# Will this change to a Trainium2 kernel pass its check?

The kernel runs 3 model parts in a row (ditxl, bertb, codegen350) on the 8 cores of one Trainium2 chip. It is written with Tile and Bass and kept as a source tree under src/, which a build step joins into one file. The check builds it, runs it in the instruction-level simulator with the race detector on, and compares the outputs with a reference. The source before the change passes.

## The change

~~~diff
--- a/src/bertb/config.py
+++ b/src/bertb/config.py
@@ -9,5 +9,5 @@
 B_V, B_O, G_A, B_A, B_DOWN, G_M, B_M, B_Q, B_K = 0, 6, 12, 18, 24, 30, 36, 42, 44
 C_GA, C_BA, C_UP, C_DOWN, ROWS = 46, 54, 62, 66, 74
 BROWS, WQKV, WO = 18, 20, 23
-WUP, WDN = (25, 26, 27, 28), (30, 31, 32, 33)
+WUP, WDN = (25, 26, 27, 28), (29, 30, 31, 32)
 
--- a/src/codegen350/config.py
+++ b/src/codegen350/config.py
@@ -5,5 +5,5 @@
 EPS = 1e-5
 PIECE = 24
 GROUP = 8
-KEYS = (34, 35, 24, 29)
+KEYS = (34, 35, 24, 33)
 
--- a/src/ditxl/down.py
+++ b/src/ditxl/down.py
@@ -2,7 +2,7 @@
 from src.common.kernel import ALU
 from src.common.stream import RING
 from src.ditxl import config as c
-BANKS = ((0, 4, 5), (1, 2, 3))
+BANKS = ((0, 4, 5), (2, 3, 1))
 SUM_BANKS = ((6, 7, 6), (1, 2, 1))
 def down(k, u, first, last_chunk):
     t, s, pe, dve = k.t, k.s, k.pe, k.dve
--- a/src/schedule.py
+++ b/src/schedule.py
@@ -75,21 +75,25 @@
     up.gelu(k, 1, 2, 3), up.gelu(k, 1, 3, 1), up.gelu(k, 1, 4, 2)
     ff.up(k), ff.residual(k)
     k.act.preload_act_table_set("natural_log_exp_and_others")
-    keys.turns(k, 3, (6, 7))
+    down.down(k, 1, 0, 1)
+    k.pe.wait_ge(k.s.bu_act, 2)
+    down.down(k, 1, 1, 2)
     ff.down(k)
-    keys.turned(k, k.pe, 5)
     ff.ln_start(k)
-    down.down(k, 1, 0, 2)
+    k.pe.wait_ge(k.s.dn_dve, 11)
+    keys.turns(k, 3, (0, 3))
     ff.ln_end(k)
     cqkv.hand_over(k)
     k.pool.wait_ge(k.s.x_hand_c, exchange.RECV)
+    keys.turned(k, k.pe, 5)
     out.rows(k, 0)
     down.down(k, 1, 2, 7)
     rot.rotation(k, 5)
     k.pe.wait_ge(k.s.bd_act, 5)
     k.pe.wait_ge(k.s.ro_act, 1)
     keys.turns(k, 5, (6, 7, 0))
-    bout.rows(k, 3)
+    k.pe.wait_ge(k.s.cr_dve, rot.COLUMNS)
+    bout.rows(k, 5)
     keys.turned(k, k.pe, 8)
     down.residual(k, 1)
 def codegen350(k):
@@ -97,14 +101,16 @@
     down.down(k, 1, 7, 8)
     cqkv.ln_end(k)
     k.pe.wait_ge(k.s.cl_act, 2)
-    keys.turns(k, 8, (6, 7, 1))
+    k.pe.wait_ge(k.s.dn_dve, 16)
+    keys.turns(k, 8, (6, 7, 2))
+    k.pe.wait_ge(k.s.br_act, 1)
     k.pe.wait_ge(k.s.cr_dve, rot.ROT)
     k.pe.wait_ge(k.s.ro_act, 2)
     keys.turned(k, k.pe, 11)
     cqkv.products(k)
-    k.pe.wait_ge(k.s.br_act, 1)
+    keys.turns(k, 11, (6,))
+    k.pe.wait_ge(k.s.cq_dve, 3)
     down.down(k, 1, 8, 9)
-    keys.turns(k, 11, (6,))
 def codegen350_scores(k):
     k.act.preload_act_table(ACT.Gelu_apprx_tanh)
     k.pe.wait_ge(k.s.dn_dve, 18)
--- a/src/stream_order.py
+++ b/src/stream_order.py
@@ -18,11 +18,11 @@
     b.up(k, 2)
     wait(s.x_hand1, RECV)
     wait(s.op_pe, 10)
-    b.up(k, 3), g.keys(k, 3), b.down(k, 0)
+    b.up(k, 3), b.down(k, 0), b.down(k, 1)
     wait(s.x_bmix, RECV)
-    b.down(k, 1), b.down(k, 2)
+    b.down(k, 2)
     wait(s.rd_pe, 3)
-    b.down(k, 3), g.keys(k, 0)
+    b.down(k, 3), g.keys(k, 3), g.keys(k, 0)
     wait(s.bo_pe, 3)
     g.qkv(k)
     wait(s.up_pe, 10)
~~~

## Review

The diff moves the down-projection calls and key turns in src/schedule.py. This look starts from that hunk: in which order do the engines get their work around lines 50 to 125, and what stands ahead of the moved calls?

~~~text
$ cat -n src/schedule.py | sed -n '48,127p'
48	    down.residual(k, 0)
49	    down.down(k, 0, 0, 6)
50	    down.down(k, 0, 6, 9)
51	    down.total(k, 0, 0), bqkv.hand_over(k, 0)
52	    down.total(k, 0, 1), bqkv.hand_over(k, 1)
53	    for m in range(2):
54	        up.late(k, m, m + 1), up.gelu(k, 1, m, m + 1)
55	    k.act.preload_act_table_set("natural_log_exp_and_others")
56	def bertb(k):
57	    bqkv.products(k), bqkv.empty(k)
58	    bheads.run(k, lambda: (down.total(k, 0, 2), boproj.residual(k)))
59	    boproj.send_mix(k, 8)
60	    up.late(k, 2, 3)
61	    k.pe.wait_ge(k.s.up_act, 6)
62	    up.late(k, 3, 1)
63	    k.pe.wait_ge(k.s.at_mix, 8)
64	    keys.turns(k, 0, (0, 4, 5))
65	    keys.turned(k, k.pe, 3)
66	    boproj.project(k)
67	    k.pe.wait_ge(k.s.up_act, 7)
68	    up.late(k, 4, 2, 0, 4)
69	    boproj.ln_start(k)
70	    up.late(k, 4, 2, 4)
71	    boproj.ln_end(k)
72	    warm(k, 0, 6)
73	    rot.ranks(k), rot.masks(k)
74	    k.act.preload_act_table(ACT.Gelu_apprx_tanh)
75	    up.gelu(k, 1, 2, 3), up.gelu(k, 1, 3, 1), up.gelu(k, 1, 4, 2)
76	    ff.up(k), ff.residual(k)
77	    k.act.preload_act_table_set("natural_log_exp_and_others")
78	    keys.turns(k, 3, (6, 7))
79	    ff.down(k)
80	    keys.turned(k, k.pe, 5)
81	    ff.ln_start(k)
82	    down.down(k, 1, 0, 2)
83	    ff.ln_end(k)
84	    cqkv.hand_over(k)
85	    k.pool.wait_ge(k.s.x_hand_c, exchange.RECV)
86	    out.rows(k, 0)
87	    down.down(k, 1, 2, 7)
88	    rot.rotation(k, 5)
89	    k.pe.wait_ge(k.s.bd_act, 5)
90	    k.pe.wait_ge(k.s.ro_act, 1)
91	    keys.turns(k, 5, (6, 7, 0))
92	    bout.rows(k, 3)
93	    keys.turned(k, k.pe, 8)
94	    down.residual(k, 1)
95	def codegen350(k):
96	    cqkv.ln_start(k)
97	    down.down(k, 1, 7, 8)
98	    cqkv.ln_end(k)
99	    k.pe.wait_ge(k.s.cl_act, 2)
100	    keys.turns(k, 8, (6, 7, 1))
101	    k.pe.wait_ge(k.s.cr_dve, rot.ROT)
102	    k.pe.wait_ge(k.s.ro_act, 2)
103	    keys.turned(k, k.pe, 11)
104	    cqkv.products(k)
105	    k.pe.wait_ge(k.s.br_act, 1)
106	    down.down(k, 1, 8, 9)
107	    keys.turns(k, 11, (6,))
108	def codegen350_scores(k):
109	    k.act.preload_act_table(ACT.Gelu_apprx_tanh)
110	    k.pe.wait_ge(k.s.dn_dve, 18)
111	    cff.up(k, 0, 2)
112	    keys.turned(k, k.pe, 12)
113	    scores.scores(k)
114	    cff.up(k, 2, 4), cff.gelu(k)
115	    k.act.preload_act_table_set("natural_log_exp_and_others")
116	    k.pe.wait_ge(k.s.cq_dve, 4)
117	    for p in range(3):
118	        down.total(k, 1, p)
119	    out.rows(k, 1)
120	def codegen350_end(k):
121	    scores.maximum(k)
122	    scores.exps(k)
123	    cff.share_start(k)
124	    cff.share_down(k, 0)
125	    k.pe.wait_ge(k.s.ro_act, 4)
126	    scores.values(k)
127	    cff.share_down(k, 1)
~~~

The order is printed: the old code ran down.down for slab 1 after keys.turns and ff.down. This look follows BANKS in the src/ditxl/down.py hunk: which banks, counts and waits does down.down use per piece, and what does dn_dve count?

~~~text
$ cat -n src/ditxl/down.py | sed -n '1,75p'
1	from src.common import exchange
2	from src.common.kernel import ALU
3	from src.common.stream import RING
4	from src.ditxl import config as c
5	BANKS = ((0, 4, 5), (1, 2, 3))
6	SUM_BANKS = ((6, 7, 6), (1, 2, 1))
7	def down(k, u, first, last_chunk):
8	    t, s, pe, dve = k.t, k.s, k.pe, k.dve
9	    if first == 0:
10	        if u == 0:
11	            for i in (c.WDN, c.WDN + 1):
12	                pe.wait_ge(k.ring[i % RING], 16 * (i // RING + 1))
13	            pe.wait_ge(s.op_act, 12)
14	        else:
15	            dve.wait_ge(s.sent_ff, 3 * exchange.SENT)
16	    for m in range(first, last_chunk):
17	        if m >= 3:
18	            pe.wait_ge(s.dn_dve, 9 * u + m - 2)
19	        ps = k.bank(BANKS[u][m % 3])[:, :384]
20	        for j, n in enumerate(c.CHUNKS):
21	            if m == 0:
22	                pe.wait_ge(s.up_act, 5 * u + j + 1)
23	            mm = pe.matmul(ps, t.d_wdn[:n, j, 128 * m : 128 * m + 128], t.d_hid[:n, j, :], start=j == 0, stop=j == 4)
24	        mm.then_inc(s.dn_pe, 1)
25	        dve.wait_ge(s.dn_pe, 9 * u + m + 1)
26	        dve.tensor_copy(t.d_part[:, :, m, :], ps.rearrange("p (s l) -> p s l", s=8)).then_inc(s.dn_dve, 1)
27	        if m % 3 == 2:
28	            p = m // 3
29	            k.pool.wait_ge(s.dn_dve, 9 * u + m + 1)
30	            f = slice(m - 2, m + 1)
31	            exchange.scatter(k, (t.d_pr0, t.d_pr1)[u][:, :, f, :], t.d_part[:, :, f, :], getattr(s, f"x_ff_{u}{p}"), "R p S m l -> S p R m l", s.sent_ff)
32	def residual(k, u):
33	    t, dve = k.t, k.dve
34	    dve.tensor_tensor(t.d_r[:, u], t.d_r[:, u], t.d_mbd[:].unsqueeze(2).to_broadcast([128, c.KC, c.L]), ALU.add).then_inc(k.s.rd_dve, 1)
35	def total(k, u, p):
36	    t, s, pe, dve = k.t, k.s, k.pe, k.dve
37	    ps = k.bank(SUM_BANKS[u][p])[:, : 3 * c.L]
38	    f = slice(3 * p, 3 * p + 3)
39	    pe.wait_ge(getattr(s, f"x_ff_{u}{p}"), exchange.RECV)
40	    if u == 0:
41	        pe.wait_ge(s.up_act, 5)
42	    else:
43	        pe.wait_ge(s.dn_dve, 18)
44	    if p == 2:
45	        pe.wait_ge(s.rd_dve, 10 * u + 4)
46	    for r in range(8):
47	        mm = pe.matmul(ps, t.ident[:], (t.d_pr0, t.d_pr1)[u][:, r, f, :], start=r == 0, stop=r == 7)
48	    mm.then_inc(s.rd_pe, 1)
49	    dve.wait_ge(s.rd_pe, 3 * u + p + 1)
50	    if p == 0:
51	        dve.wait_ge(s.rd_dve, 10 * u + 1)
52	    for m in range(3):
53	        j = 3 * p + m
54	        dve.scalar_tensor_tensor(t.d_y[:, u, j, :], ps[:, c.L * m : c.L * m + c.L], t.d_mod[:, 3, j : j + 1], t.d_r[:, u, j, :], ALU.mult, ALU.add).then_inc(s.rd_dve, 1)
~~~

down.down at lines 20-23 writes its bank from j=0 after up_act 5*u+1 alone; for slab 1 that is 6, and the new BANKS gives bank 2 to m=0. From src/schedule.py lines 68-75, up.late and up.gelu use bank 2 for m=4: which counts and waits guard it in src/ditxl/up.py?

~~~text
$ cat -n src/ditxl/up.py | sed -n '1,60p'
1	from src.common import exchange
2	from src.common.kernel import ACT
3	from src.common.stream import RING
4	from src.ditxl import config as c
5	BANKS = (1, 2, 3, 6, 7)
6	def up(k, p):
7	    t, s, pe = k.t, k.s, k.pe
8	    if p == 0:
9	        pe.wait_ge(k.ring[c.WUP % RING], 16 * (c.WUP // RING + 1))
10	    pe.wait_ge(getattr(s, f"x_h2_0{p}"), exchange.RECV)
11	    for m, n in enumerate(c.CHUNKS):
12	        for j in range(3 * p, 3 * p + 3):
13	            last = pe.matmul(k.bank(BANKS[m])[:n, :384], t.d_wup[:, j, 128 * m : 128 * m + n], t.d_h2a0[:, :, j, :], start=j == 0, stop=j == c.KC - 1)
14	        if p == c.PIECES - 1:
15	            last.then_inc(s.up_pe, 1)
16	    if p == c.PIECES - 1:
17	        for m in range(5):
18	            gelu(k, 0, m, BANKS[m])
19	def gelu(k, u, m, bank):
20	    t, s, act, n = k.t, k.s, k.act, c.CHUNKS[m]
21	    act.wait_ge(s.up_pe, 5 * u + m + 1)
22	    act.activation(t.d_hid[:n, m, :], k.bank(bank)[:n, :384], ACT.Gelu_apprx_tanh, bias=t.d_cols[:n, c.B_UP + m : c.B_UP + m + 1]).then_inc(s.up_act, 1)
23	def late(k, m, bank, first=0, last_chunk=c.KC):
24	    t, s, pe, n = k.t, k.s, k.pe, c.CHUNKS[m]
25	    if m == 0:
26	        for p in range(c.PIECES):
27	            pe.wait_ge(getattr(s, f"x_h2_1{p}"), exchange.RECV)
28	        k.act.wait_ge(s.dn_pe, 9)
29	    for j in range(first, last_chunk):
30	        last = pe.matmul(k.bank(bank)[:n, :384], t.d_wup[:, j, 128 * m : 128 * m + n], t.d_h2a1[:, :, j, :], start=j == 0, stop=j == c.KC - 1)
31	    if last_chunk == c.KC:
32	        last.then_inc(s.up_pe, 1)
~~~

The lines of src/schedule.py show ff.up between up.gelu and the moved down.down. This look asks in which file ff is, and which lines use bu_act, bd_act and dn_dve; bu_act and dn_dve are among the semaphores of the added waits, bd_act stands in an unchanged wait.

~~~text
$ grep -rnE 'bu_act|bd_act|dn_dve|import.*\bff\b|k\.bank\(' src
src/ditxl/down.py:18:            pe.wait_ge(s.dn_dve, 9 * u + m - 2)
src/ditxl/down.py:19:        ps = k.bank(BANKS[u][m % 3])[:, :384]
src/ditxl/down.py:26:        dve.tensor_copy(t.d_part[:, :, m, :], ps.rearrange("p (s l) -> p s l", s=8)).then_inc(s.dn_dve, 1)
src/ditxl/down.py:29:            k.pool.wait_ge(s.dn_dve, 9 * u + m + 1)
src/ditxl/down.py:37:    ps = k.bank(SUM_BANKS[u][p])[:, : 3 * c.L]
src/ditxl/down.py:43:        pe.wait_ge(s.dn_dve, 18)
src/ditxl/columns.py:7:    ps = k.bank(bank, dt=BF)[:, : c.M1]
src/ditxl/columns.py:15:    ps = k.bank(bank, dt=BF)[:, : c.ROWS]
src/ditxl/mod.py:10:    ps = k.bank(bank, dt=BF)[:, :2]
src/ditxl/mod.py:50:        last = pe.matmul(k.bank(bank)[:, :n], every[:, r, :], t.ident_f[:n, :n], start=r == 0, stop=r == 7)
src/ditxl/mod.py:53:    t, ps = k.t, k.bank(bank)
src/ditxl/mod.py:62:    ps = k.bank(bank)
src/ditxl/mod.py:80:    sums(k, k.bank(bank), k.t.d_wm2, range(c.M2), c.WM2)
src/ditxl/mod.py:82:    rest(k, k.bank(bank), k.t.d_wm2b, c.M2, c.WM2 + 1, k.t.d_m2, 4)
src/ditxl/mod.py:86:    rows(k, k.bank(bank), c.M2, t.d_m2, t.d_m2r, 4, 7)
src/ditxl/mod.py:94:    dve.tensor_add(t.d_mod[:].rearrange("p m f -> p (m f)"), k.bank(bank)[:, : c.M2], t.d_bm[:]).then_inc(s.md_dve, 1)
src/ditxl/own.py:9:    ps = k.bank(bank, dt=BF)[:, : c.KC * 2 * c.L].rearrange("p (f h l) -> p f h l", h=2, l=c.L)
src/ditxl/up.py:13:            last = pe.matmul(k.bank(BANKS[m])[:n, :384], t.d_wup[:, j, 128 * m : 128 * m + n], t.d_h2a0[:, :, j, :], start=j == 0, stop=j == c.KC - 1)
src/ditxl/up.py:22:    act.activation(t.d_hid[:n, m, :], k.bank(bank)[:n, :384], ACT.Gelu_apprx_tanh, bias=t.d_cols[:n, c.B_UP + m : c.B_UP + m + 1]).then_inc(s.up_act, 1)
src/ditxl/up.py:30:        last = pe.matmul(k.bank(bank)[:n, :384], t.d_wup[:, j, 128 * m : 128 * m + n], t.d_h2a1[:, :, j, :], start=j == 0, stop=j == c.KC - 1)
src/ditxl/qkv.py:23:            last = pe.matmul(k.bank(TILE_BANK[n])[:, :288], t.d_hT[:, j, 128 * n : 128 * n + 128], t.d_wqkv[:, 0:2, j, :], start=j == 0, stop=j == c.KC - 1)
src/ditxl/qkv.py:29:        src = k.bank(TILE_BANK[n])[:, :288]
src/ditxl/qkv.py:35:    ps = k.bank(V_BANK[u])
src/ditxl/qkv.py:50:        ps = k.bank(TURN_BANK[h][i], 2)
src/ditxl/qkv.py:59:    ps, bias = k.bank(TURN_BANK[h][i], 2)[: c.E, : c.T], t.d_cols[: c.E, at : at + 1]
src/ditxl/out.py:9:        ps = k.bank(b, dt=BF)[: c.L, :]
src/ditxl/ln1.py:16:    slot, xh = k.bank(3 * (j % 2), 3), t.d_xh[:, j % 3, :]
src/ditxl/ln1.py:22:    slot = k.bank(3 * (j % 2), 3)[:, : 128 * c.KC].rearrange("p (f n) -> p f n", n=128)
src/ditxl/oproj.py:18:    ps = k.bank(TURN[u], dt=BF)[:, : c.KC * c.L].rearrange("p (f l) -> p f l", l=c.L)
src/ditxl/oproj.py:32:        out = k.bank(GROUP[u][g])
src/schedule.py:2:from src.bertb import ff, qkv as bqkv
src/schedule.py:6:from src.codegen350 import ff as cff
src/schedule.py:89:    k.pe.wait_ge(k.s.bd_act, 5)
src/schedule.py:110:    k.pe.wait_ge(k.s.dn_dve, 18)
src/common/warm.py:4:        k.pe.matmul(k.bank(bank), k.t.ident[:], rhs, start=True, stop=True)
src/common/norm_t.py:15:    ps = k.bank(m.banks[0])[:, : m.tokens]
src/common/norm_t.py:23:    ps = k.bank(m.banks[0])[:, : m.tokens].unsqueeze(1).to_broadcast(shape)
src/common/norm_t.py:30:    ps = k.bank(m.banks[1])[:, : m.tokens]
src/common/attn.py:8:    return k.bank(a.slots[r % 3], 2 if a.n > 4 else 1)
src/common/attn.py:85:    o = k.bank(a.o_banks[h])
(79 lines in all)
~~~

up.py lines 19-22 show gelu(k,1,4,2) reads bank 2 on ACT and makes up_act 10; down.down m=0 writes bank 2 after up_act 6. The open question from src/schedule.py line 76: does ff.up in src/bertb/ff.py hold PE until that ACT read, and what do bu_act and ff.down order?

~~~text
$ cat -n src/bertb/ff.py | sed -n '1,75p'
1	from src.common.kernel import ACT, ALU
2	from src.common.norm_t import Norm, affine, center, copies, mean_pe, scaled, variance
3	from src.common.stream import RING
4	from src.bertb import config as c
5	UP, DOWN, STATS = (0, 3, 1), (4, 5), (6, 7)
6	PER = c.HC // 3
7	def up(k):
8	    t, s, pe, act = k.t, k.s, k.pe, k.act
9	    pe.wait_ge(s.rows_u, 16)
10	    at = lambda q, i: k.bank(UP[q])[:, c.L * i : c.L * i + c.L]
11	    for q in range(3):
12	        if q:
13	            pe.wait_ge(s.up_act, 7 + q)
14	        for i in range(PER):
15	            m = PER * q + i
16	            pe.matmul(at(q, i), t.b_up[:], t.ident[: c.HC, m : m + 1].to_broadcast([c.HC, c.L]), start=i == 0, stop=False, skip_group_check=True)
17	    for q in range(3):
18	        for i in range(PER):
19	            m = PER * q + i
20	            if m % 6 == 0:
21	                n = c.WUP[m // 6]
22	                w = (t.b_wup0, t.b_wup1, t.b_wup2, t.b_wup3)[m // 6]
23	                pe.wait_ge(k.ring[n % RING], 16 * (n // RING + 1))
24	            for j in range(c.KC):
25	                if m == 0:
26	                    pe.wait_ge(s.bo_dve, 7 + j)
27	                last = pe.matmul(at(q, i), w[:, j, 128 * (m % 6) : 128 * (m % 6) + 128], t.b_x1[:, j, :], start=False, stop=j == c.KC - 1, skip_group_check=True)
28	        last.then_inc(s.bu_pe, 1)
29	        act.wait_ge(s.bu_pe, q + 1)
30	        act.activation(t.b_hid[:, PER * q : PER * q + PER, :], k.bank(UP[q])[:, : PER * c.L].rearrange("p (m l) -> p m l", l=c.L), ACT.Gelu_apprx_tanh).then_inc(s.bu_act, 1)
31	def residual(k):
32	    t, s, dve = k.t, k.s, k.dve
33	    dve.wait_ge(s.bo_dve, 12)
34	    dve.tensor_tensor(t.b_x1b[:], t.b_x1[:], t.b_cols[:, c.B_DOWN : c.B_DOWN + 6].unsqueeze(2).to_broadcast([128, c.KC, c.L]), ALU.add).then_inc(s.bd_dve, 1)
35	def down(k):
36	    t, s, pe, dve = k.t, k.s, k.pe, k.dve
37	    for q in range(3):
38	        pe.wait_ge(s.bu_act, q + 1)
39	        for n in ((0, 1), (2,), (3,))[q]:
40	            n = c.WDN[n]
41	            pe.wait_ge(k.ring[n % RING], 16 * (n // RING + 1))
42	        for f in range(c.KC):
43	            out = k.bank(DOWN[f // 3])[:, c.L * (f % 3) : c.L * (f % 3) + c.L]
44	            for j in range(PER * q, PER * q + PER):
45	                w = (t.b_wdn0, t.b_wdn1, t.b_wdn2, t.b_wdn3)[j // 6]
46	                last = pe.matmul(out, w[:, j % 6, 128 * f : 128 * f + 128], t.b_hid[:, j, :], start=j == 0 and f % 3 == 0, stop=j == c.HC - 1, skip_group_check=True)
47	            if q == 2 and f % 3 == 2:
48	                last.then_inc(s.bd_pe, 1)
49	    dve.wait_ge(s.bd_dve, 1)
50	    for g in range(2):
51	        dve.wait_ge(s.bd_pe, g + 1)
52	        f = slice(3 * g, 3 * g + 3)
53	        out = k.bank(DOWN[g])[:, : 3 * c.L].rearrange("p (f l) -> p f l", l=c.L)
54	        dve.tensor_tensor(t.b_r[:, f, :], out, t.b_x1b[:, f, :], ALU.add).then_inc(s.bd_dve, 1)
55	def ln(k):
56	    t, s = k.t, k.s
57	    return Norm(t.b_r[:], t.b_rb[:], t.b_c[:], t.b_sq[:], t.b_rstd[:], t.b_t[:], t.eps5[:], c.D, STATS, (s.bd_pe, s.bd_dve, s.bd_act), {"pe": 2, "dve": 1, "act": 0})
58	def ln_start(k):
59	    m = ln(k)
60	    copies(k, m, 2), mean_pe(k, m, 2), center(k, m, 2)
61	def ln_end(k):
62	    m, t = ln(k), k.t
63	    variance(k, m, 2), scaled(k, m, 2), affine(k, m, 2, t.b_y[:], t.b_cols[:, c.G_M : c.G_M + 6], t.b_cols[:, c.B_M : c.B_M + 6])
~~~

ff.py lines 12-13 hold PE for up_act 8 and 9, not 10, and bu_act 1 follows the last gelu on ACT but PE waits for it after m=0. From the last hunk: do waits in src/stream_order.py put up_act ahead of a ring load that ff.up awaits?

~~~text
$ cat -n src/stream_order.py | sed -n '1,60p'
1	from src.bertb import load as b
2	from src.codegen350 import load as g
3	from src.common.exchange import RECV
4	from src.ditxl import load as d
5	def stream(k):
6	    s, wait = k.s, k.sp.wait_ge
7	    d.first(k)
8	    d.rows(k)
9	    d.second(k)
10	    b.rows(k)
11	    b.first(k)
12	    g.rows(k)
13	    g.keys(k, 2)
14	    wait(s.x_mix0, RECV)
15	    b.up(k, 0), b.up(k, 1)
16	    wait(s.at_pv, 2)
17	    wait(s.x_h2_02, RECV)
18	    b.up(k, 2)
19	    wait(s.x_hand1, RECV)
20	    wait(s.op_pe, 10)
21	    b.up(k, 3), g.keys(k, 3), b.down(k, 0)
22	    wait(s.x_bmix, RECV)
23	    b.down(k, 1), b.down(k, 2)
24	    wait(s.rd_pe, 3)
25	    b.down(k, 3), g.keys(k, 0)
26	    wait(s.bo_pe, 3)
27	    g.qkv(k)
28	    wait(s.up_pe, 10)
29	    g.keys(k, 1)
30	    wait(s.bu_pe, 3)
31	    g.ff(k, 0)
32	    wait(s.x_hand_c, RECV)
33	    wait(s.bd_pe, 2)
34	    for i in range(4):
35	        g.values(k, i)
36	    g.ff(k, 1), g.out(k)
37	    wait(s.late_v, 96)
~~~

ff.py lines 9, 23 and 26 hold PE on rows_u, ring counts and bo_dve 7 to 12. This look asks who increments rows_u and bo_dve, and every line that waits on up_act, dn_pe or bu_act, to find an indirect order for the bank 2 read.

~~~text
$ grep -rnE 'rows_u|bo_dve|up_act|dn_pe|bu_act|bu_pe|bo_act|dn_dve|RING|class Kernel|def bank|def up|def down|def keys|def qkv' src
src/ditxl/down.py:3:from src.common.stream import RING
src/ditxl/down.py:7:def down(k, u, first, last_chunk):
src/ditxl/down.py:12:                pe.wait_ge(k.ring[i % RING], 16 * (i // RING + 1))
src/ditxl/down.py:18:            pe.wait_ge(s.dn_dve, 9 * u + m - 2)
src/ditxl/down.py:22:                pe.wait_ge(s.up_act, 5 * u + j + 1)
src/ditxl/down.py:24:        mm.then_inc(s.dn_pe, 1)
src/ditxl/down.py:25:        dve.wait_ge(s.dn_pe, 9 * u + m + 1)
src/ditxl/down.py:26:        dve.tensor_copy(t.d_part[:, :, m, :], ps.rearrange("p (s l) -> p s l", s=8)).then_inc(s.dn_dve, 1)
src/ditxl/down.py:29:            k.pool.wait_ge(s.dn_dve, 9 * u + m + 1)
src/ditxl/down.py:41:        pe.wait_ge(s.up_act, 5)
src/ditxl/down.py:43:        pe.wait_ge(s.dn_dve, 18)
src/ditxl/stats.py:3:from src.common.stream import RING
src/ditxl/stats.py:8:    dve.wait_ge(k.ring[i % RING], 16 * (i // RING + 1))
src/ditxl/mod.py:4:from src.common.stream import RING
src/ditxl/mod.py:25:    pe.wait_ge(k.ring[load % RING], 16 * (load // RING + 1))
src/ditxl/mod.py:31:    pe.wait_ge(k.ring[load % RING], 16 * (load // RING + 1))
src/ditxl/own.py:2:from src.common.stream import RING
src/ditxl/own.py:8:        pe.wait_ge(k.ring[i % RING], 16 * (i // RING + 1))
src/ditxl/up.py:3:from src.common.stream import RING
src/ditxl/up.py:6:def up(k, p):
src/ditxl/up.py:9:        pe.wait_ge(k.ring[c.WUP % RING], 16 * (c.WUP // RING + 1))
src/ditxl/up.py:22:    act.activation(t.d_hid[:n, m, :], k.bank(bank)[:n, :384], ACT.Gelu_apprx_tanh, bias=t.d_cols[:n, c.B_UP + m : c.B_UP + m + 1]).then_inc(s.up_act, 1)
src/ditxl/up.py:28:        k.act.wait_ge(s.dn_pe, 9)
src/ditxl/load.py:1:from src.common.stream import RING, issue, issue_by_rank
src/ditxl/load.py:11:    k.act.wait_ge(k.ring[x % RING], 16 * (x // RING + 1))
src/ditxl/qkv.py:2:from src.common.stream import RING
src/ditxl/qkv.py:19:    pe.wait_ge(k.ring[c.WK % RING], 16 * (c.WK // RING + 1))
src/ditxl/oproj.py:4:from src.common.stream import RING
src/ditxl/oproj.py:30:            pe.wait_ge(k.ring[i % RING], 16 * (i // RING + 1))
src/schedule.py:61:    k.pe.wait_ge(k.s.up_act, 6)
src/schedule.py:67:    k.pe.wait_ge(k.s.up_act, 7)
src/schedule.py:110:    k.pe.wait_ge(k.s.dn_dve, 18)
src/common/stream.py:1:RING = 8
src/common/stream.py:2:NAMES = [f"stream{i}" for i in range(RING)]
src/common/stream.py:5:        if i >= RING:
src/common/stream.py:6:            k.sp.wait_ge(k.ring[i % RING], 16 * (i // RING))
src/common/stream.py:7:        k.sp.dma_start(dst, src).then_inc(k.ring[i % RING], 16)
src/common/stream.py:10:        if i >= RING:
src/common/stream.py:11:            k.sp.wait_ge(k.ring[i % RING], 16 * (i // RING))
src/common/stream.py:14:            k.sp.dma_start(dst, src).then_inc(k.ring[i % RING], 16)
(77 lines in all)
~~~

The stream lines hold loads on PE and receive counts; line 28 up_pe 10 stands after all b.up loads, so no up_act wait showed there. The diff moves b_wdn1 ahead of x_bmix and g.keys(k,3) behind rd_pe 3: where is b_wdn1 placed?

~~~text
$ grep -rnE 'b_wdn|g_key|b_wup[0-9]"|g_k[0-9]|"g_w|KEYS' src
src/bertb/ff.py:45:                w = (t.b_wdn0, t.b_wdn1, t.b_wdn2, t.b_wdn3)[j // 6]
src/bertb/plan.py:12:        ("b_wup0", UP, BF, "load", "bup"), ("b_wup1", UP, BF, "load", "bup"),
src/bertb/plan.py:15:    return run(at, ("b_wup2", UP, BF, "oproj", "bup"), ("b_wup3", UP, BF, "oproj", "bup"), ("b_wdn0", DN, BF, "oproj", "bdn"))
src/bertb/plan.py:17:    return run(at, ("b_wdn3", DN, BF, "bqkv", "bdn"))
src/bertb/plan.py:19:    return run(at, ("b_wdn1", DN, BF, "upc", "bdn"), ("b_wdn2", DN, BF, "upc", "bdn"), ("b_out", [L, D], BF, "bout", "bout"))
src/bertb/load.py:25:    up, dn = (t.b_wup0, t.b_wup1, t.b_wup2, t.b_wup3)[i], (t.b_wdn0, t.b_wdn1, t.b_wdn2, t.b_wdn3)[i]
src/codegen350/config.py:8:KEYS = (34, 35, 24, 29)
src/codegen350/load.py:11:    issue(k, c.KEYS[i], [piece(k, "k_past", i, (k.t.c_k0, k.t.c_k1, k.t.c_k2, k.t.c_k3)[i])])
src/codegen350/keys.py:17:        n = c.KEYS[first // c.PIECE]
~~~

The ring grep did not show who increments rows_u and bo_dve. For src/bertb this look asks for those lines and each Norm used by boproj, since bo_dve 12 holds PE at ff.py line 26, ahead of the bank 2 write.

~~~text
$ grep -rnE 'rows_u|bo_dve|up_act|bo_act|bo_pe' src/bertb
src/bertb/ff.py:9:    pe.wait_ge(s.rows_u, 16)
src/bertb/ff.py:13:            pe.wait_ge(s.up_act, 7 + q)
src/bertb/ff.py:26:                    pe.wait_ge(s.bo_dve, 7 + j)
src/bertb/ff.py:33:    dve.wait_ge(s.bo_dve, 12)
src/bertb/load.py:13:    sp.dma_start(t.b_up[:], k.ins["bertb_b_up"].rearrange("(n p) -> n p", p=128)).then_inc(k.s.rows_u, 16)
src/bertb/oproj.py:11:    dve.tensor_tensor(t.b_xb[:], t.d_y[:, 0, : c.KC, :], t.b_cols[:, c.B_O : c.B_O + 6].unsqueeze(2).to_broadcast([128, c.KC, c.L]), ALU.add).then_inc(s.bo_dve, 1)
src/bertb/oproj.py:21:    last.then_inc(s.bo_pe, 1)
src/bertb/oproj.py:22:    dve.wait_ge(s.bo_pe, 1)
src/bertb/oproj.py:23:    dve.tensor_tensor(t.b_mT[:], ps, t.b_cols[:, c.B_V : c.B_V + 6].unsqueeze(2).to_broadcast([128, c.KC, c.L]), ALU.add).then_inc(s.bo_dve, 1)
src/bertb/oproj.py:25:    pe.wait_ge(s.bo_dve, 2)
src/bertb/oproj.py:32:        last.then_inc(s.bo_pe, 1)
src/bertb/oproj.py:33:        dve.wait_ge(s.bo_pe, 2 + g)
src/bertb/oproj.py:35:        dve.tensor_tensor(t.b_r[:, f, :], out.rearrange("p (f l) -> p f l", l=c.L), t.b_xb[:, f, :], ALU.add).then_inc(s.bo_dve, 1)
src/bertb/oproj.py:38:    return Norm(t.b_r[:], t.b_rb[:], t.b_c[:], t.b_sq[:], t.b_rstd[:], t.b_t[:], t.eps5[:], c.D, STATS, (s.bo_pe, s.bo_dve, s.bo_act), {"pe": 3, "dve": 2, "act": 0})
~~~

DVE makes bo_dve in oproj.py lines 11, 23 and 35, the last two after bo_pe waits; none of the printed lines there waits on up_act, so bank 2 stays unordered so far. plan.py line 19 gives b_wdn1 the phase upc: which tiles stand in the phases of the plans?

~~~text
$ grep -rnE '"upc"|"bout"|upc\(|def .*\(at|"mix"|"b_mix|mixg|import.*plan|k\.bank = |def bank' src
src/ditxl/plan.py:5:def columns(at):
src/ditxl/plan.py:19:def early(at):
src/ditxl/plan.py:31:def middle(at):
src/ditxl/plan.py:33:def rows(at):
src/ditxl/plan.py:47:def ff(at):
src/ditxl/plan.py:52:        ("d_hid", [128, 5, 384], BF, "upc", "cqkv"), ("d_part", every, BF, "dnc", "cattn"), ("d_pr1", every, BF, "oproj", "cattn"),
src/common/arena.py:6:PHASES = ["load", "ln1", "qkv", "attn", "oproj", "upc", "dnc", "upn", "bqkv", "battn", "dnn", "nout", "boproj", "bup", "bdn", "bout", "cqkv", "cattn", "cout"]
src/common/arena.py:13:def run(at, *entries):
src/common/attn.py:95:        dve.wait_ge(s.at_mix, a.b["mix"] + 2)
src/common/attn.py:97:    dve.wait_ge(s.at_mix, a.b["mix"] + 2 * h + 1)
src/common/kernel.py:16:    def bank(self, b, n=1, dt=F32):
src/plan.py:3:from src.bertb import plan as b
src/plan.py:4:from src.codegen350 import plan as c
src/plan.py:5:from src.ditxl import plan as d
src/bertb/plan.py:5:def columns(at):
src/bertb/plan.py:8:def first(at):
src/bertb/plan.py:14:def ff(at):
src/bertb/plan.py:16:def over_round0(at):
src/bertb/plan.py:18:def over_wo(at):
src/bertb/plan.py:19:    return run(at, ("b_wdn1", DN, BF, "upc", "bdn"), ("b_wdn2", DN, BF, "upc", "bdn"), ("b_out", [L, D], BF, "bout", "bout"))
src/bertb/plan.py:20:def over_up(at):
src/bertb/plan.py:22:def acts(at):
src/bertb/plan.py:26:        ("b_xa", [128, 8, KC, L], BF, "upc", "bqkv"),
src/bertb/plan.py:27:        *((f"b_{n}{h}", [128, T], BF, "upc", "battn") for n in ("qT", "kT") for h in range(2)),
src/bertb/plan.py:28:        ("b_vT", [128, T], BF, "bqkv", "bqkv"), ("b_vA", [128, NT, 2, E + 1], BF, "upc", "battn"),
src/bertb/plan.py:30:        ("b_mix", [128, NT, 128], BF, "battn", "battn"), ("b_mr", [L, 8, 128], BF, "upc", "boproj"), ("b_mT", ch, BF, "boproj", "boproj"),
src/bertb/plan.py:33:        ("b_x1", ch, BF, "boproj", "bdn"), ("b_y", ch, BF, "bdn", "bout"),
src/codegen350/plan.py:6:def consts(at):
src/codegen350/plan.py:14:def key(at, i, first):
src/codegen350/plan.py:16:def received(at):
src/codegen350/plan.py:18:def values(at, *pieces):
src/codegen350/plan.py:19:    return run(at, *((f"c_v{i}", CACHE, BF, "bout", "cattn") for i in pieces))
src/codegen350/plan.py:20:def wo(at):
src/codegen350/plan.py:21:    return run(at, ("c_wo", [128, 2, D], BF, "bout", "cout"))
src/codegen350/plan.py:22:def wqkv(at):
src/codegen350/plan.py:24:def weights(at):
src/codegen350/plan.py:26:def acts(at):
src/codegen350/plan.py:30:        ("c_x", x, BF, "bout", "cout"), ("c_c", x, BF, "cqkv", "cqkv"), ("c_sq", x, BF, "cqkv", "cqkv"), ("c_rstd", h, F32, "cqkv", "cqkv"),
~~~

The verdict on the bank 2 overlap hangs on what the detector calls a race, which no printed line has shown. This look asks whether docs/ describes the race detector as judging by ordering through semaphores or by simulated time.

~~~text
$ grep -rnE '[Rr]ace detector|race condition|happens.before|vector clock|detect_race' docs
(library or docs, not printed)
~~~

The docs grep points to memories/02-psum.md line 206: accesses of two engines to one bank within the same 32-partition quadrant raise PsumBankConflict in the simulator's race detector unless ordered, whatever the bytes. The printed plan lines left the occupants of b_wdn1's bytes unshown. From the hit at src/common/kernel.py line 16: does bank give fixed addresses, and does the kernel add waits of its own?

~~~text
$ cat -n src/common/kernel.py | sed -n '1,50p'
1	from types import SimpleNamespace
2	from concourse import mybir
3	from src.common.arena import BANK, place_all
4	from src.common.stream import NAMES as STREAM
5	BF, F32 = mybir.dt.bfloat16, mybir.dt.float32
6	ALU, ACT, AX = mybir.AluOpType, mybir.ActivationFunctionType, mybir.AxisListType
7	class Kernel:
8	    def __init__(self, tc, ins, outs, sems, plan, psum):
9	        nc = tc.nc
10	        self.tc, self.nc, self.ins, self.outs = tc, nc, ins, outs
11	        self.pe, self.act, self.dve, self.pool, self.sp = nc.tensor, nc.scalar, nc.vector, nc.gpsimd, nc.sync
12	        self.s = SimpleNamespace(**{n: tc.alloc_semaphore(n) for n in sems})
13	        self.t = place_all(nc, plan)
14	        self.psum = psum
15	        self.ring = [getattr(self.s, n) for n in STREAM]
16	    def bank(self, b, n=1, dt=F32):
17	        v = self.psum[:, b * BANK : (b + n) * BANK]
18	        return v if dt == F32 else v.bitcast(dt)
~~~

src/common/kernel.py lines 16-18 return a fixed slice of one PSUM tensor, and lines 8-18 add no waits. The bank 2 hazard stands, while the placement of b_wdn1 and the unread parts of src/codegen350/keys.py stay open. Does the check report the bank 2 pair as a race?

## Verdict

1. The change moves down.down(k,1,0,1) from behind ff.down to directly behind ff.up on PE, and turns BANKS[1] to (2,3,1), so m=0 writes bank 2.
2. Bank 2 holds m=4 from up.late(k,4,2). ACT reads it in up.gelu(k,1,4,2), which makes up_act 10 (up.py:19-22).
3. Before, PE passed bu_act 1 to 3 in ff.down (ff.py:38). ACT makes these after that gelu, and m=0 used bank 1, last read by the third ff gelu, which makes bu_act 3.
4. Now PE has up_act 8 and 9 (ff.py:13). At down.py:20-23 it waits for up_act 6 at j=0 and writes bank 2 with start; up_act 10 is awaited at j=4, after four writes. The new bu_act 2 wait stands behind m=0.
5. No indirect order showed: none of the bo_dve lines read waits on up_act, and the stream waits for up_pe 10 only after the b.up loads. The unordered ACT read and PE write of bank 2 weigh most and come out as a race.
6. m=1 uses bank 3, read by the second ff gelu; bu_act 2 covers it. m=2 uses bank 1, read by the third; ff.down's bu_act 3 covers it.
7. Ring indices 29 to 33 match the new stream order of down 0 to 3 and keys 3.
8. Open: who shares the bytes of b_wdn1, now loaded before x_bmix, and the banks of the later keys.turns and bout.rows. They weigh less.

Forecast: data race.

## The check

~~~text
tile_stack_ditxl_bertb_codegen350.py: 43 modules, 1848 lines
E   concourse.bass_interp.WorkerRaceCondition: Worker process crashed during simulation: 1 (exit code 1), 2 (exit code 1), 3 (exit code 1), 4 (exit code 1), 5 (exit code 1), 6 (exit code 1), 7 (exit code 1), 8 (exit code 1)
E   Worker 1 raised bass_rust.PsumBankConflict: PSUM bank conflict (core 0): PE WRITE(banks) and the earlier Activation READ(banks) both use PSUM bank 2, partitions 0-31, and nothing orders them: the earlier instruction is Activation instruction #82 and engine PE is only synchronized with Activation instructions through #81. Two engines may not access one 2048-byte PSUM bank within the same 32-partition quadrant at the same time, reads included and whether or not their bytes overlap (here partitions 0-63 on Activation and 0-127 on PE): the bank is one single-ported RAM per partition and the hardware does not arbitrate. On trn2 the NEFF runs to completion and NRT reports TRAINIUM_NC_ERROR_TYPE_PSUM_COLLISION (NRT_EXEC_COMPLETED_WITH_ERR, code 1004), a colliding read can return corrupted data and a colliding Activation or DVE write is mostly dropped; measured for every pairing of a PE write, an Activation read or write and a DVE read or write in one block, clean across quadrants and across banks. Order the two with a semaphore wait, or put them on different banks. (neuron-cc's schedule
E   Prior Instruction I-3622 : ACT Activation wait:S[up_pe]>=10 out=[dt.bfloat16@timed_kernel/d_hid_156_set+1536:[[1920, 64], [1, 384]]] in=[dt.float32@banks_set+1024:[[4096, 64], [1, 384]], dt.float32@timed_kernel/d_cols_100_set+67:[[72, 64], [1, 1]], 1, 0] func=ActivationFunctionType.Gelu_apprx_tanh  update:S[up_act]++1 layer=timed_kernel
E   Current Instruction I-3815 :  PE Matmult wait:S[up_act]>=6 out=[dt.float32@banks_set+1024:[[4096, 128], [1, 384]]] in=[dt.bfloat16@timed_kernel/d_hid_156_set:[[1920, 128], [1, 384]], dt.bfloat16@timed_kernel/d_wdn_172_set:[[5760, 128], [1, 128]]] start_tensor_calc=True stop_tensor_calc=False tile_size=(128, 128) tile_position=(0, 0)  layer=timed_kernel
E   Prior READ AP: PhysicalAccessPattern(ap=[[4096, 64], [1, 384]], offset=1024, dtype=dt.float32, dynamic_ap_info=None, memref='banks', memsetref='banks_set', shape_register=None, bass_ap=None)
E   Current WRITE AP: PhysicalAccessPattern(ap=[[4096, 128], [1, 384]], offset=1024, dtype=dt.float32, dynamic_ap_info=None, memref='banks', memsetref='banks_set', shape_register=None, bass_ap=None)
E   Prior Instruction Traceback:
E     File "test_sim_stack_ditxl_bertb_codegen350.py", line 1161, in test_tile_stack_ditxl_bertb_codegen350
E       _rtest()
E     File "test_sim_stack_ditxl_bertb_codegen350.py", line 867, in test_tile_stack_ditxl_bertb_codegen350
E       _ret = tile_stack_ditxl_bertb_codegen350_kernel(tc, ins, outs)
E     File "src/main.py:27, in tile_stack_ditxl_bertb_codegen350_kernel
E       schedule__program(k)
E     File "src/schedule.py:152, in schedule__program
E       schedule__bertb(k)
E     File "src/schedule.py:75, in schedule__bertb
E       ditxl_up__gelu(k, 1, 2, 3), ditxl_up__gelu(k, 1, 3, 1), ditxl_up__gelu(k, 1, 4, 2)
E     File "src/ditxl/up.py:22, in ditxl_up__gelu
E       act.activation(t.d_hid[:n, m, :], k.bank(bank)[:n, :384], common_kernel__ACT.Gelu_apprx_tanh, bias=t.d_cols[:n, ditxl_config__B_UP + m : ditxl_config__B_UP + m + 1]).then_inc(s.up_act, 1)
E   Current Instruction Traceback:
E     File "test_sim_stack_ditxl_bertb_codegen350.py", line 1161, in test_tile_stack_ditxl_bertb_codegen350
E       _rtest()
E     File "test_sim_stack_ditxl_bertb_codegen350.py", line 867, in test_tile_stack_ditxl_bertb_codegen350
E       _ret = tile_stack_ditxl_bertb_codegen350_kernel(tc, ins, outs)
E     File "src/main.py:27, in tile_stack_ditxl_bertb_codegen350_kernel
E       schedule__program(k)
E     File "src/schedule.py:152, in schedule__program
E       schedule__bertb(k)
E     File "src/schedule.py:78, in schedule__bertb
E       ditxl_down__down(k, 1, 0, 1)
E     File "src/ditxl/down.py:23, in ditxl_down__down
E       mm = pe.matmul(ps, t.d_wdn[:n, j, 128 * m : 128 * m + 128], t.d_hid[:n, j, :], start=j == 0, stop=j == 4)
E   (The other workers' errors are in this exception's `raised`, and on stderr.)
1 failed
~~~

## Finding the cause

The verdict's question is answered: the check reports a PSUM bank conflict on bank 2 between the ACT gelu of up.py line 22 and the PE matmul of down.py line 23. This patch puts one PE wait for up_act 10 between ff.up and the moved down.down. Does the kernel then pass?

The message names the ACT activation waiting on up_pe 10, up.gelu(k,1,4,2) at src/schedule.py line 75, and the PE matmul of down.down(k,1,0,1) at line 78, both on PSUM bank 2. The gelu reads bank 2 and raises up_act to 10. PE has waited for up_act 8 and 9 in ff.up (src/bertb/ff.py line 13), and the first matmul of m=0 waits for 6 (down.py line 22), so it writes bank 2 with no order after that read; up_act 10 is awaited at j=4. The change set it off by BANKS[1] = (2, 3, 1) together with the move of m=0 ahead of ff.down, whose bu_act wait had followed the gelu on ACT.

~~~diff
--- a/src/schedule.py
+++ b/src/schedule.py
@@ -75,6 +75,7 @@
     up.gelu(k, 1, 2, 3), up.gelu(k, 1, 3, 1), up.gelu(k, 1, 4, 2)
     ff.up(k), ff.residual(k)
     k.act.preload_act_table_set("natural_log_exp_and_others")
+    k.pe.wait_ge(k.s.up_act, 10)
     down.down(k, 1, 0, 1)
     k.pe.wait_ge(k.s.bu_act, 2)
     down.down(k, 1, 1, 2)
~~~

The bank 2 conflict should be gone, since PE waits for the tenth gelu before its first write. ACT makes up_act 10 without any later PE work, so no cycle arises from the wait. The kernel likely passes; the unread placement of b_wdn1 and the later key turns remain the risk.

~~~text
tile_stack_ditxl_bertb_codegen350.py: 43 modules, 1849 lines
Relative error of output 0 in the simulator: 2.491e-03
Relative error of output 1 in the simulator: 5.698e-03
Relative error of output 2 in the simulator: 7.306e-03
1 passed
~~~

## Why

In src/schedule.py the change calls down.down(k, 1, 0, 1) after ff.up and ahead of ff.down, and in src/ditxl/down.py it gives m=0 PSUM bank 2. ACT reads that bank in up.gelu(k, 1, 4, 2), which raises up_act to 10. PE had waited for up_act 8 and 9 in ff.up, and the first matmul of m=0 waits for 6. The check raised PsumBankConflict for this pair. With one added PE wait for up_act 10 before the call, it passed. No run separates the move from the new bank.

The first PE write of down.down for slab 1 failed where no PE wait covered the last gelu read of its bank, and held where one did: ff.down's bu_act waits before the change, up_act 10 in the version that passed.

Read before the verdict: src/schedule.py:48-127, src/ditxl/down.py:1-75, src/ditxl/up.py:1-60, src/bertb/ff.py:1-75, src/stream_order.py:1-60, src/common/kernel.py:1-50.
